# Will this change to a Trainium2 kernel pass its check?

The kernel runs 3 model parts in a row (vith, minicpm2, bitnet) on the 8 cores of one Trainium2 chip. It is written with Tile and Bass and kept as a source tree under src/, which a build step joins into one file. The check builds it, runs it in the instruction-level simulator with the race detector on, and compares the outputs with a reference. The source before the change passes.

## The change

~~~diff
--- a/src/common/attention.py
+++ b/src/common/attention.py
@@ -50,13 +50,19 @@
     def mix(u):
         for v in range(max(0, u - 1), u + 1):
             wait(pe, *stored[v])
-        free[u % 2] = mixes[u](banks.TURNS[u % 2])
+        pending.append((u % 2, mixes[u](banks.TURNS[u % 2])))
+    def take_mixes():
+        while pending:
+            slot, take = pending.pop()
+            free[slot] = take()
+    pending = []
     score(0)
     for step in range(n + 2):
         if step + 1 < n:
             score(step + 1)
         if step < n:
             peak(step)
+        take_mixes()
         yield
         if 0 <= step - 1 < n:
             turn(step - 1)
@@ -64,4 +70,5 @@
             store(step - 2)
             if step - 2 in mixes:
                 mix(step - 2)
+    take_mixes()
 
--- a/src/common/matmul.py
+++ b/src/common/matmul.py
@@ -22,6 +22,10 @@
         yield
     while filled:
         evacuate()
+def by(steps, stage):
+    for i, _ in enumerate(stage):
+        if i % steps == steps - 1:
+            yield
 def warm(k, bank, steps, count):
     for step in range(steps):
         for _ in range(count):
--- a/src/minicpm2/attention.py
+++ b/src/minicpm2/attention.py
@@ -21,8 +21,11 @@
         for c in range(last + 1):
             rows, lo = TILE_SIZES[c], max(0, TILE_STARTS[c] - part.first)
             mm = nc.tensor.matmul(ps[:, lo:], lhsT=sb["m_v"][0:rows, c, :], rhs=sb[f"m_pt{n}"][0:rows, j, c, lo:], start=c == 0, stop=c == last)
-        wait(nc.vector, k.pe, k.pe.mark(mm))
-        return k.dve, k.dve.mark(nc.vector.tensor_copy(sb[f"m_mix{2 if j == 2 else '01'}{n}"][row : row + DIM, :], ps))
+        done = k.pe.mark(mm)
+        def take():
+            wait(nc.vector, k.pe, done)
+            return k.dve, k.dve.mark(nc.vector.tensor_copy(sb[f"m_mix{2 if j == 2 else '01'}{n}"][row : row + DIM, :], ps))
+        return take
     return go
 def run(k, part, heads=range(HEADS)):
     sb, n = k.sb, part.name
--- a/src/schedule.py
+++ b/src/schedule.py
@@ -1,6 +1,6 @@
 from src.bitnet import cache as b_cache, down as b_down, mix as b_mix, mlp as b_mlp, norms as b_norms, oproj as b_oproj, qkv as b_qkv, rope as b_rope, scores as b_scores, tables as b_tables
 from src.common import banks, consts, vectors
-from src.common.matmul import warm
+from src.common.matmul import by, warm
 from src.common.parts import A, B, C, V0, V1
 from src.common.section import weave
 from src.minicpm2 import attention as m_attention, mlp as m_mlp, norms as m_norms, oproj as m_oproj, output as m_output, qkv as m_qkv, tables as m_tables
@@ -32,7 +32,7 @@
     weave(k, "b_tables", b_tables.build(k))
     k.stage = "v_attn"
     mixed = {}
-    weave(k, "v_attn", v_attention.run(k, mixed), (stream.beside(14, 3), 0, 1), (warm(k, banks.SUM, 10, 2), 0, 1), (v_oproj.run(k, V0, mixed=mixed), 6, 1))
+    weave(k, "v_attn", v_attention.run(k, mixed), (stream.beside(8, 2), 0, 1), (warm(k, banks.SUM, 10, 1), 0, 1), (by(3, v_oproj.run(k, V0, mixed=mixed)), 7, 1))
     v_oproj.share(k, V0)
     weave(k, "v_oproj1", v_oproj.run(k, V1, banks=banks.HIGH))
     v_oproj.share(k, V1)
@@ -42,11 +42,11 @@
     weave(k, "v_norm1", b_cache.turns(k, keys), (v_norms.second(k, V1), 2, 1), (m_mlp.clear(k), 7, 1))
     v_norms.share(k, V1)
     k.stage = "v_mlp"
-    weave(k, "v_up0", v_mlp.up(k, V0), (stream.beside(5), 0, 1))
-    weave(k, "v_down0", v_mlp.down(k, V0), (stream.beside(1), 0, 1))
+    weave(k, "v_up0", v_mlp.up(k, V0), (stream.beside(6), 0, 1))
+    weave(k, "v_down0", v_mlp.down(k, V0), (stream.beside(5), 0, 1))
     v_oproj.share(k, V0)
     weave(k, "v_up1", v_mlp.up(k, V1, banks=banks.HIGH[:2]))
-    weave(k, "v_down1", v_mlp.down(k, V1, every=5), (_v0_to_m(k), 1, 1), (stream.beside(3), 0, 1))
+    weave(k, "v_down1", v_mlp.down(k, V1, every=5), (_v0_to_m(k), 1, 1), (stream.beside(4), 0, 1))
     m_norms.share(k, A)
     m_norms.share(k, B)
     v_oproj.share(k, V1)
--- a/src/vith/attention.py
+++ b/src/vith/attention.py
@@ -11,9 +11,12 @@
         ps = k.bank(bank, DIM, part.count)
         for c in range(4):
             mm = pe.matmul(ps, lhsT=sb["v_v"][:, c, j * DIM : (j + 1) * DIM], rhs=sb[f"v_pt{n}"][:, j, c, :], start=c == 0, stop=c == 3)
-        wait(k.nc.vector, k.pe, k.pe.mark(mm))
-        mixed[n] = k.dve.mark(k.nc.vector.tensor_copy(sb[f"v_mix{n}"][:, j, :], ps))
-        return k.dve, mixed[n]
+        done = k.pe.mark(mm)
+        def take():
+            wait(k.nc.vector, k.pe, done)
+            mixed[n] = k.dve.mark(k.nc.vector.tensor_copy(sb[f"v_mix{n}"][:, j, :], ps))
+            return k.dve, mixed[n]
+        return take
     return go
 def run(k, mixed):
     units, mixes = [], {}
~~~

## Review

The diff moves the copy out of mix(u) in src/common/attention.py into take_mixes, which stands before the yield. The whole file before the change: what do free, stored, turn and score wait for, and where does the old mix stand against the yield?

~~~text
$ cat -n src/common/attention.py | sed -n '1,70p'
1	from src.common import banks
2	from src.common.hw import ALU, FN, X
3	from src.common.section import wait
4	RING = 3
5	def used_banks(units):
6	    return (*banks.SCORES[: len(units)], *banks.TURNS[: len(units)])
7	class Unit:
8	    def __init__(self, rows, keys, score, starts, store):
9	        self.rows, self.keys, self.score, self.starts, self.store = rows, keys, score, starts, store
10	def run(k, units, p_ring, stat, mixes, by_act):
11	    pe, dve, act = k.nc.tensor, k.nc.vector, k.nc.scalar
12	    n = len(units)
13	    scored, peaked, exped, normed, turned, stored = ({} for _ in range(6))
14	    free = {}
15	    ident = k.sb["ident"]
16	    def score(u):
17	        unit = units[u]
18	        if u - 3 in exped:
19	            wait(pe, k.act, exped[u - 3])
20	        scored[u] = k.pe.mark(unit.score(k.bank(banks.SCORES[u % 3], unit.rows, unit.keys)))
21	    def peak(u):
22	        unit, st = units[u], stat[0 : units[u].rows, u, :]
23	        ps = k.bank(banks.SCORES[u % 3], unit.rows, unit.keys)
24	        wait(dve, k.pe, scored[u])
25	        peaked[u] = k.dve.mark(dve.reduce_max(st[:, 0:1], ps, axis=X, negate=True))
26	        wait(act, k.dve, peaked[u])
27	        if u - RING in turned:
28	            wait(act, k.pe, turned[u - RING])
29	        p = p_ring[0 : unit.rows, u % RING, 0 : unit.keys]
30	        exped[u] = k.act.mark(act.activation(p, ps, FN.Exp, bias=st[:, 0:1], accum_out=st[:, 1:2]))
31	    def turn(u):
32	        unit, st = units[u], stat[0 : units[u].rows, u, :]
33	        p = p_ring[0 : unit.rows, u % RING, :]
34	        wait(dve, k.act, exped[u])
35	        wait(dve, k.dve, k.dve.mark(dve.reciprocal(st[:, 2:3], st[:, 1:2])))
36	        normed[u] = k.dve.mark(dve.tensor_scalar(p[:, 0 : unit.keys], p[:, 0 : unit.keys], st[:, 2:3], None, op0=ALU.mult))
37	        if u % 2 in free:
38	            wait(pe, *free[u % 2])
39	        wait(pe, k.dve, normed[u])
40	        ps = k.bank16(banks.TURNS[u % 2], 128, len(unit.starts) * unit.rows)
41	        for c, at in enumerate(unit.starts):
42	            tr = pe.transpose(ps[:, c * unit.rows : (c + 1) * unit.rows], p[:, at : at + 128], ident[0 : unit.rows, 0 : unit.rows])
43	        turned[u] = k.pe.mark(tr)
44	    def store(u):
45	        unit = units[u]
46	        src = k.bank16(banks.TURNS[u % 2], 128, len(unit.starts) * unit.rows).rearrange("p (c n) -> p c n", n=unit.rows)
47	        line, engine, copy = (k.act, act, act.copy) if by_act(u) else (k.dve, dve, dve.tensor_copy)
48	        wait(engine, k.pe, turned[u])
49	        stored[u] = free[u % 2] = (line, line.mark(copy(unit.store, src)))
50	    def mix(u):
51	        for v in range(max(0, u - 1), u + 1):
52	            wait(pe, *stored[v])
53	        free[u % 2] = mixes[u](banks.TURNS[u % 2])
54	    score(0)
55	    for step in range(n + 2):
56	        if step + 1 < n:
57	            score(step + 1)
58	        if step < n:
59	            peak(step)
60	        yield
61	        if 0 <= step - 1 < n:
62	            turn(step - 1)
63	        if 0 <= step - 2 < n:
64	            store(step - 2)
65	            if step - 2 in mixes:
66	                mix(step - 2)
~~~

Lines 50-66 show mix(u) setting free[u % 2] after turn and store, with no yield between it and the next score and peak, so take_mixes likely sets free before turn(u + 2) at line 38. Which callers hand in mixes, and which lines read mixed, v_mix or m_mix?

~~~text
$ grep -rnE 'attention\.run|attention import|mixes|mixed|v_mix|m_mix|TURNS|SCORES|HIGH|banks\.SUM|stream\.beside|weave\(|def weave|warm\(' src
src/minicpm2/output.py:13:    yield from residual.add(k, k.sb[f"m_x{n}"][:, t, :], rs, banks.SUM, scale=DAMP, copy16=k.sb[f"m_y{n}"][:, t, :], keep=False)
src/minicpm2/plan.py:52:        (f"m_mix01{_n}", (128, _p.count), BF16, _attn[0], _oproj),
src/minicpm2/plan.py:53:        (f"m_mix2{_n}", (128, _p.count), BF16, _attn[0], _oproj),
src/minicpm2/attention.py:25:        return k.dve, k.dve.mark(nc.vector.tensor_copy(sb[f"m_mix{2 if j == 2 else '01'}{n}"][row : row + DIM, :], ps))
src/minicpm2/attention.py:29:    units, mixes = [], {}
src/minicpm2/attention.py:35:        mixes[len(units) - 1] = _mix(k, part, j)
src/minicpm2/attention.py:37:        k.dve.mark(k.nc.vector.memset(sb[f"m_mix2{n}"][64:128, :], 0.0))
src/minicpm2/attention.py:38:    yield from attention.run(k, units, sb["m_p"], sb["m_stat"], mixes, by_act=lambda u: u % 2 == 0)
src/minicpm2/attention.py:43:        dve=[*banks, *names, *[f"m_mix{m}{n}" for m in ("01", "2") if set(heads) & ({0, 1} if m == "01" else {2})]],
src/minicpm2/norms.py:23:    x_at, _ = yield from residual.add(k, x, sb[f"m_rs{n}"][:], banks.SUM, scale=DAMP)
src/minicpm2/oproj.py:6:    w, mix = (sb["m_wo01"], sb["m_wo2"]), (sb[f"m_mix01{n}"], sb[f"m_mix2{n}"])
src/minicpm2/oproj.py:10:        2, banks, ["m_wo01", "m_wo2", f"m_mix01{n}", f"m_mix2{n}"],
src/schedule.py:12:    weave(k, "vectors_clear", vectors.clear(k))
src/schedule.py:16:    weave(k, "embed", embed.turn(k))
src/schedule.py:18:        weave(k, f"v_first{half.name}", v_norms.first(k, half))
src/schedule.py:23:    weave(k, "vectors", vectors.turn(k, 3))
src/schedule.py:25:        weave(k, f"v_bias{half.name}", v_norms.add_bias(k, half, "vith_b_o"))
src/schedule.py:26:    weave(k, "warm_start", warm(k, 3, 1, 8))
src/schedule.py:29:    weave(k, "v_qkv0", v_qkv.run(k, V0), (stream.beside(6), 0, 1))
src/schedule.py:30:    weave(k, "v_qkv1", v_qkv.run(k, V1), (stream.beside(6), 0, 1))
src/schedule.py:31:    weave(k, "m_tables", m_tables.turn(k))
src/schedule.py:32:    weave(k, "b_tables", b_tables.build(k))
src/schedule.py:34:    mixed = {}
src/schedule.py:35:    weave(k, "v_attn", v_attention.run(k, mixed), (stream.beside(14, 3), 0, 1), (warm(k, banks.SUM, 10, 2), 0, 1), (v_oproj.run(k, V0, mixed=mixed), 6, 1))
src/schedule.py:37:    weave(k, "v_oproj1", v_oproj.run(k, V1, banks=banks.HIGH))
src/schedule.py:39:    weave(k, "v_norm0", v_norms.second(k, V0))
src/schedule.py:42:    weave(k, "v_norm1", b_cache.turns(k, keys), (v_norms.second(k, V1), 2, 1), (m_mlp.clear(k), 7, 1))
src/schedule.py:45:    weave(k, "v_up0", v_mlp.up(k, V0), (stream.beside(5), 0, 1))
src/schedule.py:46:    weave(k, "v_down0", v_mlp.down(k, V0), (stream.beside(1), 0, 1))
src/schedule.py:48:    weave(k, "v_up1", v_mlp.up(k, V1, banks=banks.HIGH[:2]))
src/schedule.py:49:    weave(k, "v_down1", v_mlp.down(k, V1, every=5), (_v0_to_m(k), 1, 1), (stream.beside(3), 0, 1))
src/schedule.py:62:    weave(k, "m_qkva", warm(k, 3, 1, 8), (m_qkv.run(k, A), 0, 1), (m_norms.keep_input(k, A), 0, 1))
src/schedule.py:63:    weave(k, "m_attna", m_attention.run(k, A), (m_qkv.run(k, B), 0, 1), (stream.beside(8, 2), 0, 1), (v_output.turn(k, V0, (2, 2)), 0, 1))
src/schedule.py:65:    weave(k, "m_oproja", m_oproj.run(k, A))
src/schedule.py:67:    weave(k, "m_firstc", _v1_to_m(k), (m_norms.keep_input(k, B), 3, 1))
src/schedule.py:69:    weave(k, "m_attnb01", m_attention.run(k, B, (0, 1)), (m_norms.second(k, A), 3, 1), (m_norms.keep_input(k, C), 1, 1), (warm(k, 0, 6, 2), 0, 1))
src/schedule.py:71:    weave(k, "v_rows1", v_output.turn(k, V1, banks.TURNS))
src/schedule.py:73:    weave(k, "m_gatea", m_mlp.gate_up(k, A, every=12, lag=1), (m_attention.run(k, B, (2,)), 0, 1), (stream.beside(5), 0, 1))
src/schedule.py:74:    weave(k, "m_downa", m_mlp.down(k, A))
src/schedule.py:76:    weave(k, "m_oprojb", m_oproj.run(k, B, banks=banks.HIGH))
(95 lines in all)
~~~

The printed lines name two attention callers (the list was cut at 40 of 95) and mixed going to v_oproj at src/schedule.py:35. Hazards so far: v_oproj reads v_mix before mixed holds its last copy; freed banks; stream order. When does v_oproj.run read mixed?

~~~text
$ cat -n src/vith/oproj.py | sed -n '1,50p'
1	from src.common import exchange, partial
2	from src.common.banks import PRODUCTS
3	from src.common.section import wait
4	from src.vith.config import HEADS, TILES
5	def run(k, part, banks=PRODUCTS, mixed=None):
6	    sb, n = k.sb, part.name
7	    if mixed is not None:
8	        wait(k.nc.tensor, k.dve, mixed[n])
9	    yield from partial.project(
10	        k, part, sb[f"v_part{n}"][:], range(TILES),
11	        lambda s, m: sb["v_wo"][:, s, m * 128 : (m + 1) * 128], lambda s: sb[f"v_mix{n}"][:, s, :],
12	        HEADS, banks, ["v_wo", f"v_mix{n}"],
13	    )
14	def share(k, part):
15	    exchange.swap(k, k.sb[f"v_rs{part.name}"][:], k.sb[f"v_part{part.name}"][:])
~~~

The weave call at src/schedule.py:35 carries a start and a rate number for each stage; the diff changes the start of v_oproj from 6 to 7 and wraps its run in by(3). In src/common/section.py, imported by src/common/attention.py:3 for wait: what do the two numbers mean, and does wait record or skip anything?

~~~text
$ cat -n src/common/section.py | sed -n '1,60p'
1	from contextlib import contextmanager
2	SETS = 3
3	class Line:
4	    def __init__(self, tc, name):
5	        self.sem, self.count = tc.alloc_semaphore(name), 0
6	    def mark(self, inst):
7	        inst.then_inc(self.sem, 1)
8	        self.count += 1
9	        return self.count
10	def wait(engine, line, count):
11	    if count:
12	        engine.wait_ge(line.sem, count)
13	class Lines:
14	    def __init__(self, tc):
15	        self.sets = [{n: Line(tc, f"{n}{i}") for n in ("pe", "act", "dve", "pool")} for i in range(SETS)]
16	        self.turn = 0
17	    def next(self):
18	        self.turn += 1
19	        lines = self.sets[self.turn % SETS]
20	        for line in lines.values():
21	            line.count = 0
22	        return lines
23	@contextmanager
24	def section(k, name):
25	    lines = k.lines.next()
26	    k.pe, k.act, k.dve, k.pool = (lines[n] for n in ("pe", "act", "dve", "pool"))
27	    k.done = {}
28	    with k.tc.tile_critical(name=name, done=k.done):
29	        yield
30	        for line in lines.values():
31	            if line.count:
32	                k.done.setdefault((line.sem, line.count), [])
33	def weave(k, name, main, *others):
34	    with section(k, name):
35	        for i, _ in enumerate(main):
36	            for stage, first, every in others:
37	                if i >= first and (i - first) % every == 0:
38	                    next(stage, None)
39	        for stage, _, _ in others:
40	            for _ in stage:
41	                pass
~~~

The diff changes the numbers given to stream.beside in src/schedule.py at lines 35, 45, 46 and 49. In src/common/stream.py, the likely home of beside: what does each number mean, which pieces does it move, and what guards the memory that they land in?

~~~text
$ cat -n src/common/stream.py | sed -n '1,70p'
1	from src.common.section import section
2	RING = 6
3	class Load:
4	    def __init__(self, name, src, stage, view=lambda t: t[:], cut=1):
5	        self.name, self.src, self.stage, self.view, self.cut = name, src, stage, view, cut
6	    def pieces(self):
7	        return [(self, i) for i in range(self.cut)]
8	    def operands(self, k, i):
9	        dst, src = self.view(k.sb[self.name]), self.src(k)
10	        if self.cut == 1:
11	            return dst, src
12	        n = dst.shape[1]
13	        lo, hi = i * n // self.cut, (i + 1) * n // self.cut
14	        return dst[:, lo:hi], src[:, lo:hi]
15	class Stream:
16	    def __init__(self, k, loads, stages):
17	        self.k, self.stages = k, stages
18	        self.queue = [piece for load in loads for piece in load.pieces()]
19	        self.issued, self.counts = 0, {}
20	        self.ring = [k.tc.alloc_semaphore(f"load{i}") for i in range(RING)]
21	    def _issue(self):
22	        k, (load, i) = self.k, self.queue.pop(0)
23	        assert self.stages.index(load.stage) <= self.stages.index(k.stage), f"{load.name} is not due in {k.stage}"
24	        if self.counts.get("section") is not k.done:
25	            self.counts = {"section": k.done}
26	        slot = self.issued % RING
27	        sem, before = self.ring[slot], self.counts.get(slot, 0)
28	        if before:
29	            k.nc.sync.wait_ge(sem, before)
30	        dst, src = load.operands(k, i)
31	        k.nc.sync.dma_start(dst, src).then_inc(sem, 16)
32	        self.counts[slot] = before + 16
33	        k.done.setdefault((sem, before + 16), []).append(k.sb[load.name][:])
34	        self.issued += 1
35	    def now(self, count):
36	        for _ in range(count):
37	            with section(self.k, f"load_{self.issued}"):
38	                self._issue()
39	    def beside(self, count, each=1, behind="pe"):
40	        k = self.k
41	        line = getattr(k, behind)
42	        while not line.count:
43	            yield
44	        while count > 0:
45	            k.nc.sync.wait_ge(line.sem, line.count)
46	            for _ in range(min(each, count)):
47	                self._issue()
48	            count -= each
49	            yield
~~~

Line 22 of stream.py pops pieces from one queue in order, so the totals 14+5+1+3=23 and 8+6+5+4=23 agree after src/schedule.py:49, but pieces 9 to 14 leave v_attn. v_oproj waits once for mixed[n] at oproj.py:8. Which stages, sections and other stream calls stand around these lines in schedule.py?

~~~text
$ cat -n src/schedule.py | sed -n '8,66p'
8	STAGES = ["start", "v_qkv", "v_attn", "v_mlp", "m_ab", "m_c", "b_attn", "b_oproj", "b_mlp", "tail", "end"]
9	def _start(k, stream):
10	    embed.load(k)
11	    embed.load_vectors(k)
12	    weave(k, "vectors_clear", vectors.clear(k))
13	    consts.build(k)
14	    stream.now(3)
15	    vectors.load(k)
16	    weave(k, "embed", embed.turn(k))
17	    for half in (V0, V1):
18	        weave(k, f"v_first{half.name}", v_norms.first(k, half))
19	        v_norms.share(k, half)
20	    m_tables.load(k, k.nc.sync)
21	    b_tables.load(k, k.nc.sync)
22	    m_tables.build(k)
23	    weave(k, "vectors", vectors.turn(k, 3))
24	    for half in (V0, V1):
25	        weave(k, f"v_bias{half.name}", v_norms.add_bias(k, half, "vith_b_o"))
26	    weave(k, "warm_start", warm(k, 3, 1, 8))
27	def _vith(k, stream):
28	    k.stage = "v_qkv"
29	    weave(k, "v_qkv0", v_qkv.run(k, V0), (stream.beside(6), 0, 1))
30	    weave(k, "v_qkv1", v_qkv.run(k, V1), (stream.beside(6), 0, 1))
31	    weave(k, "m_tables", m_tables.turn(k))
32	    weave(k, "b_tables", b_tables.build(k))
33	    k.stage = "v_attn"
34	    mixed = {}
35	    weave(k, "v_attn", v_attention.run(k, mixed), (stream.beside(14, 3), 0, 1), (warm(k, banks.SUM, 10, 2), 0, 1), (v_oproj.run(k, V0, mixed=mixed), 6, 1))
36	    v_oproj.share(k, V0)
37	    weave(k, "v_oproj1", v_oproj.run(k, V1, banks=banks.HIGH))
38	    v_oproj.share(k, V1)
39	    weave(k, "v_norm0", v_norms.second(k, V0))
40	    v_norms.share(k, V0)
41	    keys = [(lo, min(60, lo + 8), (5, 6, 3, 4)[i % 4], i % 2 == 0) for i, lo in enumerate(range(0, 60, 8))]
42	    weave(k, "v_norm1", b_cache.turns(k, keys), (v_norms.second(k, V1), 2, 1), (m_mlp.clear(k), 7, 1))
43	    v_norms.share(k, V1)
44	    k.stage = "v_mlp"
45	    weave(k, "v_up0", v_mlp.up(k, V0), (stream.beside(5), 0, 1))
46	    weave(k, "v_down0", v_mlp.down(k, V0), (stream.beside(1), 0, 1))
47	    v_oproj.share(k, V0)
48	    weave(k, "v_up1", v_mlp.up(k, V1, banks=banks.HIGH[:2]))
49	    weave(k, "v_down1", v_mlp.down(k, V1, every=5), (_v0_to_m(k), 1, 1), (stream.beside(3), 0, 1))
50	    m_norms.share(k, A)
51	    m_norms.share(k, B)
52	    v_oproj.share(k, V1)
53	def _v0_to_m(k):
54	    yield from v_output.finish(k, V0)
55	    for part in (A, B):
56	        yield from m_norms.first(k, part, k.dve.count)
57	def _v1_to_m(k):
58	    yield from v_output.finish(k, V1)
59	    yield from m_norms.first(k, C, k.dve.count)
60	def _minicpm2(k, stream):
61	    k.stage = "m_ab"
62	    weave(k, "m_qkva", warm(k, 3, 1, 8), (m_qkv.run(k, A), 0, 1), (m_norms.keep_input(k, A), 0, 1))
63	    weave(k, "m_attna", m_attention.run(k, A), (m_qkv.run(k, B), 0, 1), (stream.beside(8, 2), 0, 1), (v_output.turn(k, V0, (2, 2)), 0, 1))
64	    v_output.store(k, V0)
65	    weave(k, "m_oproja", m_oproj.run(k, A))
66	    m_oproj.share(k, A)
~~~

src/common/stream.py:3 builds each load as Load(name, src, stage, view, cut), and line 23 checks its stage. The diff delays loads 9 to 14 of v_attn to v_up0. In which order do the loads stand, and with which cut?

~~~text
$ grep -rnE 'Load\(|Stream\(|stream\.now|LOADS|STAGES|SCORES *=|TURNS *=|PRODUCTS *=|HIGH *=|SUM *=|^ *SUM|HEADS *=' src
src/main.py:8:from src.schedule import STAGES, run
src/main.py:15:    arena = Arena(nc, consts.ENTRIES + vectors.ENTRIES + norm.ENTRIES + vith.ENTRIES + minicpm2.ENTRIES + bitnet.ENTRIES, STAGES)
src/main.py:20:        run(k, Stream(k, vith.LOADS + bitnet.KEYS + minicpm2.LOADS + bitnet.LOADS, STAGES))
src/minicpm2/config.py:5:HEADS = 3
src/minicpm2/plan.py:63:LOADS = [
src/minicpm2/plan.py:64:    Load("m_wqkv", _tiles("minicpm2_w_q", cols=slice(0, 128)), "v_qkv", _part(0, 128)),
src/minicpm2/plan.py:65:    Load("m_wqkv", _tiles("minicpm2_w_k"), "v_qkv", _part(128, 192)),
src/minicpm2/plan.py:66:    Load("m_wqkv", _tiles("minicpm2_w_q", cols=slice(128, 192)), "v_qkv", _part(192, 256)),
src/minicpm2/plan.py:67:    Load("m_wqkv", _tiles("minicpm2_w_v"), "v_qkv", _part(256, 320)),
src/minicpm2/plan.py:68:    Load("m_wo01", lambda k: k.ins["minicpm2_w_o"][0:128, :], "v_attn"),
src/minicpm2/plan.py:69:    Load("m_wo2", lambda k: k.ins["minicpm2_w_o"][128:192, :], "v_attn", lambda t: t[0:64, :]),
src/minicpm2/plan.py:70:    Load("m_wgate", _tiles("minicpm2_w_gate"), "v_attn", cut=4),
src/minicpm2/plan.py:71:    Load("m_wup", _tiles("minicpm2_w_up"), "v_attn", cut=4),
src/minicpm2/plan.py:72:    Load("m_wdown", lambda k: k.ins["minicpm2_w_down"][0:384, :].rearrange("(t p) m -> p t m", p=128), "v_attn", lambda t: t[:, 0:3, :], cut=3),
src/minicpm2/plan.py:73:    Load("m_wdown", lambda k: k.ins["minicpm2_w_down"][384:480, :], "v_attn", lambda t: t[32:128, 3, :]),
src/schedule.py:8:STAGES = ["start", "v_qkv", "v_attn", "v_mlp", "m_ab", "m_c", "b_attn", "b_oproj", "b_mlp", "tail", "end"]
src/schedule.py:14:    stream.now(3)
src/common/banks.py:1:PRODUCTS = (0, 1)
src/common/banks.py:3:HIGH = (3, 4, 5, 6)
src/common/banks.py:4:SUM = 2
src/common/banks.py:6:SCORES = (3, 4, 5)
src/common/banks.py:7:TURNS = (6, 7)
src/vith/config.py:4:HEADS = 2
src/vith/plan.py:47:LOADS = [
src/vith/plan.py:48:    Load("v_wv", _perm("vith_w_v"), "start"),
src/vith/plan.py:49:    Load("v_wq", _perm("vith_w_q"), "start"),
src/vith/plan.py:50:    Load("v_wk", _perm("vith_w_k"), "start"),
src/vith/plan.py:51:    Load("v_wo", _rows("vith_w_o", DIM), "start"),
src/vith/plan.py:52:    Load("v_wup", _rows("vith_w_up"), "start", cut=5),
src/vith/plan.py:53:    Load("v_wdown", _rows("vith_w_down"), "start", cut=5),
src/bitnet/config.py:9:HEADS = KV * GROUPS
src/bitnet/plan.py:56:KEYS = [Load("b_kraw", _pairs("bitnet_k_past"), "v_qkv", cut=6)]
src/bitnet/plan.py:57:LOADS = [
src/bitnet/plan.py:58:    Load("b_wqkv", _tiles("bitnet_w_q"), "m_ab", _part(0, Q_COLS), cut=5),
src/bitnet/plan.py:59:    Load("b_wqkv", _tiles("bitnet_w_k"), "m_ab", _part(Q_COLS, KV_END)),
src/bitnet/plan.py:60:    Load("b_wqkv", _tiles("bitnet_w_v"), "m_ab", _part(KV_END, QKV)),
src/bitnet/plan.py:61:    Load("b_v", _pairs("bitnet_v_past"), "m_ab", cut=6),
src/bitnet/plan.py:62:    Load("b_wo", _tiles("bitnet_w_o"), "b_attn", cut=5),
src/bitnet/plan.py:63:    Load("b_wgate", _tiles("bitnet_w_gate"), "b_oproj", cut=5),
src/bitnet/plan.py:64:    Load("b_wup", _tiles("bitnet_w_up"), "b_oproj", cut=5),
(41 lines in all)
~~~

Queue order from the plan lines: v_attn drops its last 6 of 14, which are the last m_wqkv piece, m_wo01, m_wo2 and three m_wgate pieces, and those now follow v_norm1. m_mlp.clear runs in v_norm1 (schedule.py:42), between old and new issue. What does clear write, and with which records?

~~~text
$ cat -n src/minicpm2/mlp.py | sed -n '1,60p'
1	from src.common import exchange, partial
2	from src.common.banks import PRODUCTS
3	from src.common.hw import ALU, FN, LN_EXP
4	from src.common.matmul import pipeline
5	from src.common.section import wait
6	from src.minicpm2.config import HID_STARTS, HID_TILES, TILES
7	def gate_up(k, part, lo=0, hi=HID_TILES, every=None, lag=0):
8	    nc, sb, n = k.nc, k.sb, part.name
9	    h = sb[f"m_hall{n}"][:].rearrange("p r (t n) -> p r t n", n=part.width)
10	    each = min(hi - lo, 512 // part.count // 2 * 2)
11	    jobs = [(m, w) for m in range(lo, hi, each) for w in ("m_wgate", "m_wup")]
12	    groups = [
13	        (128, part.count, [[(sb[w][:, t, at : at + 128], h[:, :, t, :]) for t in range(TILES)] for at in HID_STARTS[m : m + each]])
14	        for m, w in jobs
15	    ]
16	    size, gated, multiplied = each * part.count, {}, {}
17	    def take(g, ps, v):
18	        m, w = jobs[g]
19	        gate = sb["m_gate"][:, 0:size]
20	        if w == "m_wgate":
21	            if m == lo:
22	                nc.scalar.preload_act_table_set("silu_and_others")
23	            wait(nc.scalar, k.pe, v)
24	            wait(nc.scalar, k.dve, multiplied.get(m - each, 0))
25	            gated[m] = k.act.mark(nc.scalar.activation(gate, ps, FN.Silu))
26	            if m + each == hi:
27	                nc.scalar.preload_act_table_set(LN_EXP)
28	            return k.act, gated[m]
29	        wait(nc.vector, k.act, gated[m])
30	        wait(nc.vector, k.pe, v)
31	        out = sb[f"m_hid{n}"][:, m : m + each, :].rearrange("p t n -> p (t n)")
32	        multiplied[m] = k.dve.mark(nc.vector.tensor_tensor(out, gate, ps, op=ALU.mult))
33	        return k.dve, multiplied[m]
34	    yield from pipeline(k, groups, PRODUCTS, take, every, lag)
35	    k.finish(pe=[*PRODUCTS, "m_wgate", "m_wup", f"m_hall{n}"], act=[*PRODUCTS, "m_gate"], dve=[*PRODUCTS, "m_gate", f"m_hid{n}"])
36	def halves(first):
37	    return range(0, TILES // 2) if first else range(TILES // 2, TILES)
38	def clear(k):
39	    k.dve.mark(k.nc.vector.memset(k.sb["m_wdown"][0:32, HID_TILES - 1, :], 0.0))
40	    k.dve.mark(k.nc.vector.memset(k.sb["m_wo2"][64:128, :], 0.0))
41	    k.finish(dve=["m_wdown", "m_wo2"])
42	    yield
43	def down(k, part, every=None, banks=PRODUCTS, half=None):
44	    sb, n = k.sb, part.name
45	    tiles = range(TILES) if half is None else halves(half)
46	    yield from partial.project(
47	        k, part, sb[f"m_part{n}"][:], tiles,
48	        lambda s, m: sb["m_wdown"][:, s, m * 128 : (m + 1) * 128], lambda s: sb[f"m_hid{n}"][:, s, :],
49	        HID_TILES, banks, ["m_wdown", f"m_hid{n}"], every,
50	    )
51	def share_half(k, part, first):
52	    t = halves(first)
53	    cols = slice(t[0] * part.width, (t[-1] + 1) * part.width)
54	    exchange.swap(k, k.sb[f"m_rs{part.name}"][:, :, cols], k.sb[f"m_part{part.name}"][:, :, cols])
~~~

schedule.py:35 shows v_oproj entering at main step 6 before the change, and 7 in threes after it. The diff sets mixed[n] inside take in src/vith/attention.py. How many units come before the last V0 mix, and which tiles and banks does the end of run record for the dve line?

~~~text
$ cat -n src/vith/attention.py | sed -n '1,50p'
1	from src.common import attention
2	from src.common.hw import TOKENS
3	from src.common.parts import HALVES
4	from src.common.section import wait
5	from src.vith.config import DIM, HEADS
6	def _score(k, j, at):
7	    return lambda ps: k.nc.tensor.matmul(ps, lhsT=k.sb["v_q"][:, j, at : at + 128], rhs=k.sb["v_k"][:, j, :], start=True, stop=True)
8	def _mix(k, part, j, mixed):
9	    sb, pe, n = k.sb, k.nc.tensor, part.name
10	    def go(bank):
11	        ps = k.bank(bank, DIM, part.count)
12	        for c in range(4):
13	            mm = pe.matmul(ps, lhsT=sb["v_v"][:, c, j * DIM : (j + 1) * DIM], rhs=sb[f"v_pt{n}"][:, j, c, :], start=c == 0, stop=c == 3)
14	        wait(k.nc.vector, k.pe, k.pe.mark(mm))
15	        mixed[n] = k.dve.mark(k.nc.vector.tensor_copy(sb[f"v_mix{n}"][:, j, :], ps))
16	        return k.dve, mixed[n]
17	    return go
18	def run(k, mixed):
19	    units, mixes = [], {}
20	    for part in HALVES:
21	        for j in range(HEADS):
22	            for i in range(2):
23	                store = k.sb[f"v_pt{part.name}"][:, j, :, i * 128 : (i + 1) * 128]
24	                units.append(attention.Unit(128, TOKENS, _score(k, j, part.first + i * 128), range(0, TOKENS, 128), store))
25	            mixes[len(units) - 1] = _mix(k, part, j, mixed)
26	    yield from attention.run(k, units, k.sb["v_p"], k.sb["v_stat"], mixes, by_act=lambda u: u % 2 == 0)
27	    used, names = attention.used_banks(units), ["v_pt0", "v_pt1", "v_p", "v_stat"]
28	    k.finish(pe=[*used, *names, "v_q", "v_k", "v_v", "ident"], act=[*used, *names], dve=[*used, *names, "v_mix0", "v_mix1"])
29	    yield
~~~

The diff's matmul.py hunk adds by() after a loop that ends in evacuate, and warm's count falls from 2 to 1. Which waits does the loop in src/common/matmul.py place around its banks, and does warm with one matmul a step still record its bank?

~~~text
$ cat -n src/common/matmul.py | sed -n '1,45p'
1	from src.common.section import wait
2	def pipeline(k, groups, banks, take, every=None, lag=0):
3	    assert lag < len(banks)
4	    pe, free, filled, issued = k.nc.tensor, {}, [], 0
5	    def evacuate():
6	        g, ps, count = filled.pop(0)
7	        free[banks[g % len(banks)]] = take(g, ps, count)
8	    for g, (rows, cols, products) in enumerate(groups):
9	        bank = banks[g % len(banks)]
10	        if bank in free:
11	            wait(pe, *free[bank])
12	        ps = k.bank(bank, rows, cols * len(products))
13	        for i, steps in enumerate(products):
14	            for s, (lhsT, rhs) in enumerate(steps):
15	                mm = pe.matmul(ps[:, i * cols : (i + 1) * cols], lhsT=lhsT, rhs=rhs, start=s == 0, stop=s == len(steps) - 1)
16	                issued += 1
17	                if every and issued % every == 0 and (s < len(steps) - 1 or i < len(products) - 1):
18	                    yield
19	        filled.append((g, ps, k.pe.mark(mm)))
20	        if len(filled) > lag:
21	            evacuate()
22	        yield
23	    while filled:
24	        evacuate()
25	def warm(k, bank, steps, count):
26	    for step in range(steps):
27	        for _ in range(count):
28	            mm = k.nc.tensor.matmul(k.bank(bank, 128, 512), lhsT=k.sb["ident"][:], rhs=k.sb["filler"][:], start=True, stop=True)
29	        k.pe.mark(mm)
30	        if step == steps - 1:
31	            k.finish(pe=[bank, "ident", "filler"])
32	        yield
~~~

Lines 39-40 of minicpm2/mlp.py clear rows 0:32 of the last tile of m_wdown and rows 64:128 of m_wo2, disjoint from plan.py:69 and 72-73; mixed["0"] likely comes with unit 3. Bank 2 is recorded at matmul.py:31. Open: section ends and memory placement. Which lines define k.finish, Arena and the m_ entries moved by the later loads?

~~~text
$ grep -rnE 'def finish|setdefault\(|class Arena|self\.(stages|places|spans|offset|alive)|alloc_|tile_pool|tc\.tile|\(f?"(m_wqkv|m_wo01|m_wo2|m_wgate|m_wup|m_wdown|b_kraw|v_wup|v_wdown|v_wo|v_mix.*|v_part.*)", \(|^_[a-z]+ *=|^_[a-z]+, ' src
src/minicpm2/output.py:10:def finish(k, part, half=None):
src/minicpm2/plan.py:11:    ("m_wqkv", (128, TILES, PARTS), BF16, "v_qkv", "m_c"),
src/minicpm2/plan.py:12:    ("m_wo01", (128, WIDTH), BF16, "v_attn", "b_mlp"),
src/minicpm2/plan.py:13:    ("m_wo2", (128, WIDTH), BF16, "v_attn", "b_mlp"),
src/minicpm2/plan.py:14:    ("m_wgate", (128, TILES, HIDDEN), BF16, "v_attn", "tail"),
src/minicpm2/plan.py:15:    ("m_wup", (128, TILES, HIDDEN), BF16, "v_attn", "tail"),
src/minicpm2/plan.py:16:    ("m_wdown", (128, HID_TILES, WIDTH), BF16, "v_attn", "tail"),
src/common/section.py:5:        self.sem, self.count = tc.alloc_semaphore(name), 0
src/common/section.py:28:    with k.tc.tile_critical(name=name, done=k.done):
src/common/section.py:32:                k.done.setdefault((line.sem, line.count), [])
src/common/arena.py:35:class Arena:
src/common/arena.py:40:        self.slab = nc.alloc_sbuf_tensor("arena", [128, (top - nc.sbuf_base) // 2], BF16)
src/common/arena.py:41:        self.sb = {e[0]: nc.alloc_sbuf_tensor_at(e[0], list(e[1]), e[2], offset=at[e[0]]) for e in entries}
src/common/arena.py:43:        self.banks = [nc.alloc_psum_tensor(f"bank{i}", [128, 512], F32) for i in range(8)]
src/common/stream.py:17:        self.k, self.stages = k, stages
src/common/stream.py:20:        self.ring = [k.tc.alloc_semaphore(f"load{i}") for i in range(RING)]
src/common/stream.py:23:        assert self.stages.index(load.stage) <= self.stages.index(k.stage), f"{load.name} is not due in {k.stage}"
src/common/stream.py:33:        k.done.setdefault((sem, before + 16), []).append(k.sb[load.name][:])
src/common/vectors.py:19:    rows, sp, landed = k.sb["vec_rows"], k.nc.sync, k.tc.alloc_semaphore("vectors")
src/common/vectors.py:21:    with k.tc.tile_critical(name="vectors_load", done=done):
src/common/kernel.py:14:    def finish(self, **used):
src/common/kernel.py:18:            listed = self.done.setdefault((line.sem, line.count), [])
src/vith/output.py:6:def finish(k, part):
src/vith/plan.py:15:    ("v_wo", (DIM, HEADS, WIDTH), BF16, "start", "v_attn"),
src/vith/plan.py:16:    ("v_wup", (128, TILES, HIDDEN), BF16, "start", "v_mlp"),
src/vith/plan.py:17:    ("v_wdown", (128, HID_TILES, WIDTH), BF16, "start", "v_mlp"),
src/vith/plan.py:37:        (f"v_mix{_n}", (DIM, HEADS, _p.count), BF16, "v_attn", "v_attn"),
src/vith/plan.py:38:        (f"v_part{_n}", (128, CORES, TILES * _w), BF16, "v_attn", "v_mlp" if _p is V0 else "m_ab"),
src/bitnet/plan.py:10:    ("b_kraw", (128, PAIRS, DIM), BF16, "v_qkv", "v_mlp"),
~~~

Load slots now run 23-28 in v_up0 and 29-33 in v_down0, so slots 5,0,1,2,3 (mod 6) recur in adjacent sections, as slots 3-8 and 9-14 did in v_qkv0 and v_qkv1. What do the pages say of tile_critical and its done map?

~~~text
$ grep -rnE 'tile_critical|done=|done map|alloc_semaphore' docs
(library or docs, not printed)
~~~

The src lines show static placement in arena.py:35-43, and the m_ weights live from v_attn or earlier. Of a section with done=, the docs page on Tile says that its values are counted from entry, so that several sections can use one semaphore, and that a tile listed under more than one key is done with once every one of them is reached. Unread: partial.project, kernel.py:14-18 and Tile's section code. Does the changed kernel pass the check?

## Verdict

1. The change delays the mix copies, runs v_oproj in threes from step 7, and moves six loads out of v_attn.
2. TURNS banks: mix(u) ends step u+2. take_mixes sets free[u % 2] in step u+3, before turn(u+2) waits on it (attention.py:37-38). No yield lies between mix and take. The last take precedes finish (vith/attention.py:28).
3. v_mix: two heads of two units put the last V0 mix at unit 3 (vith/attention.py:20-25). Its take precedes yield 6, and v_oproj waits for mixed from step 7 (oproj.py:8). From yield 6 on, mixed holds its final count for V0.
4. Deadlock: each wait in the lines read names a count that was already marked, so no cycle shows there.
5. Loads: the order is kept and 14+5+1+3 = 8+6+5+4 = 23. The six b_kraw pieces are still issued by the end of v_attn, before b_cache: the first in v_qkv1, the others in v_attn. The moved pieces are m_ weights, and m_qkva starts after line 49. Their places are reserved from v_attn or earlier (plan.py:11-16).
6. m_mlp.clear now precedes the m_wo2 load, but rows 64:128 and 0:64 are disjoint.
7. Slots 5,0,1,2,3 recur in adjacent sections. The page on Tile counts from section entry, and v_qkv0 and v_qkv1 share slots alike; Tile's code was not read, so this risk weighs most and is likely harmless.
8. Open: partial.project's evacuation and records under by(3) were not read; by only drops yields, so a fault is unlikely.

Forecast: passes.

## The check

~~~text
tile_stack_vith_minicpm2_bitnet.py: 50 modules, 1744 lines
Relative error of output 0 in the simulator: 3.357e-03
Relative error of output 1 in the simulator: 3.805e-03
Relative error of output 2 in the simulator: 6.495e-03
1 passed
~~~

## What the pass rests on

The check passed with the largest relative error 6.495e-03, so the answer held; partial.project and kernel.py stay unread. The candidate is take_mixes standing before turn, which sets free and puts the copy ahead of normed on DVE. Do bank and bank16 in src/common/kernel.py give the same PSUM bytes through different tensors?

~~~text
$ cat -n src/common/kernel.py | sed -n '1,30p'
1	from src.common.hw import BF16
2	from src.common.section import Lines
3	class Kernel:
4	    def __init__(self, tc, ins, outs, arena):
5	        self.tc, self.nc, self.ins, self.outs = tc, tc.nc, ins, outs
6	        self.sb, self.banks = arena, arena.banks
7	        self.lines = Lines(tc)
8	        self.dram = {}
9	    def bank(self, i, rows, cols, row0=0, col0=0):
10	        return self.banks[i][row0 : row0 + rows, col0 : col0 + cols]
11	    def bank16(self, i, rows, cols, row0=0, col0=0):
12	        view = self.banks[i][row0 : row0 + rows, :].bitcast(BF16)
13	        return view[:, col0 : col0 + cols]
14	    def finish(self, **used):
15	        for name, things in used.items():
16	            line = getattr(self, name)
17	            assert line.count, name
18	            listed = self.done.setdefault((line.sem, line.count), [])
19	            listed.extend((self.banks[t] if isinstance(t, int) else self.sb[t])[:] for t in things)
20	    def named(self, *aps):
21	        return [self.sb.name_of[ap.tensor.name] for ap in aps]
~~~

An earlier grep shows src/common/arena.py placing each entry at an offset (line 41) and allocating eight PSUM banks (line 43); kernel.py:12 takes the bf16 view by a bitcast. The candidate break lets transposes land in a bank before the mix copy reads it. How does arena.py build its banks, and is a second tensor laid over them?

~~~text
$ cat -n src/common/arena.py | sed -n '30,60p'
30	        else:
31	            return out, max(hi for _, hi, _, _ in placed)
32	        queue.remove(name)
33	        queue.insert(max(0, len(out) // 2), name)
34	    raise AssertionError(f"{name}: no room for {size} bytes")
35	class Arena:
36	    def __init__(self, nc, entries, stages):
37	        base = -(-nc.sbuf_base // ALIGN) * ALIGN
38	        at, top = lay(entries, stages, base, nc.sbuf_usable_end - SPARE)
39	        print(f"SBUF plan: {top - base} bytes from {base} of {nc.sbuf_usable_end}")
40	        self.slab = nc.alloc_sbuf_tensor("arena", [128, (top - nc.sbuf_base) // 2], BF16)
41	        self.sb = {e[0]: nc.alloc_sbuf_tensor_at(e[0], list(e[1]), e[2], offset=at[e[0]]) for e in entries}
42	        self.name_of = {t.name: n for n, t in self.sb.items()}
43	        self.banks = [nc.alloc_psum_tensor(f"bank{i}", [128, 512], F32) for i in range(8)]
44	    def __getitem__(self, name):
45	        return self.sb[name]
~~~

kernel.py:9-13 shows bank16 as a bitcast of the same bank tensor, and arena.py:43 makes each bank once, so transposes and mixes share one tensor. With take_mixes after turn, the transposes of unit u+2 would be issued without the copy of mix u ahead of them. Does the race detector report that bank?

The call of take_mixes before the yield, and so before turn(step - 1), sets free for the bank and puts the mix copy ahead of the normalisation on DVE. turn(u + 2) waits on PE for both. If the call stands after turn, PE waits for the store of unit u and for normed[u + 2], neither of which lies behind the copy of mix u. The transposes can then overwrite the TURNS bank while DVE reads it, which should give a data race. mixed is still set before step 7.

~~~diff
--- a/src/common/attention.py
+++ b/src/common/attention.py
@@ -62,10 +62,10 @@
             score(step + 1)
         if step < n:
             peak(step)
-        take_mixes()
         yield
         if 0 <= step - 1 < n:
             turn(step - 1)
+        take_mixes()
         if 0 <= step - 2 < n:
             store(step - 2)
             if step - 2 in mixes:
~~~

The simulator's race detector should stop the run with a RaceCondition on bank 6 or 7, likely bank 7 in v_attn, between a PE transpose of a later unit and the DVE copy of a mix.

~~~text
tile_stack_vith_minicpm2_bitnet.py: 50 modules, 1744 lines
E   concourse.bass_interp.WorkerRaceCondition: Worker process crashed during simulation: 1 (exit code 1), 2 (exit code 1), 3 (exit code 1), 4 (exit code 1), 5 (exit code 1), 6 (exit code 1), 7 (exit code 1), 8 (exit code 1)
E   Worker 1 raised bass_rust.PsumBankConflict: PSUM bank conflict (core 0): DVE READ(bank7) and the earlier PE WRITE(bank7) both use PSUM bank 7, partitions 0-31, and nothing orders them: the earlier instruction is PE instruction #236 and engine DVE is only synchronized with PE instructions through #230. Two engines may not access one 2048-byte PSUM bank within the same 32-partition quadrant at the same time, reads included and whether or not their bytes overlap (here partitions 0-127 on PE and 0-79 on DVE): the bank is one single-ported RAM per partition and the hardware does not arbitrate. On trn2 the NEFF runs to completion and NRT reports TRAINIUM_NC_ERROR_TYPE_PSUM_COLLISION (NRT_EXEC_COMPLETED_WITH_ERR, code 1004), a colliding read can return corrupted data and a colliding Activation or DVE write is mostly dropped; measured for every pairing of a PE write, an Activation read or write and a DVE read or write in one block, clean across quadrants and across banks. Order the two with a semaphore wait, or put them on different banks. (neuron-cc's scheduler fences such pairs, in a p
E   Prior Instruction I-839 :  PE Matmult out=[dt.bfloat16@bank7_set+384:[[1024, 128], [1, 128]]] in=[dt.bfloat16@timed_kernel/ident_94_set:[[128, 128], [1, 128]], dt.bfloat16@timed_kernel/v_p_136_set+384:[[1536, 128], [1, 128]]] start_tensor_calc=True stop_tensor_calc=True is_transpose=True tile_size=(128, 128) tile_position=(0, 0)  update:S[pe1]++1 layer=timed_kernel
E   Current Instruction I-841 : DVE TensorCopy wait:S[pe1]>=22 out=[dt.bfloat16@timed_kernel/v_mix0_143_set:[[512, 80], [1, 256]]] in=[dt.float32@bank7_set:[[512, 80], [1, 256]]]  update:S[dve1]++1 layer=timed_kernel
E   Prior WRITE AP: PhysicalAccessPattern(ap=[[1024, 128], [1, 128]], offset=384, dtype=dt.bfloat16, dynamic_ap_info=None, memref='bank7', memsetref='bank7_set', shape_register=None, bass_ap=None)
E   Current READ AP: PhysicalAccessPattern(ap=[[512, 80], [1, 256]], offset=0, dtype=dt.float32, dynamic_ap_info=None, memref='bank7', memsetref='bank7_set', shape_register=None, bass_ap=None)
E   Prior Instruction Traceback:
E     File "test_sim_stack_vith_minicpm2_bitnet.py", line 1161, in test_tile_stack_vith_minicpm2_bitnet
E       _rtest()
E     File "test_sim_stack_vith_minicpm2_bitnet.py", line 867, in test_tile_stack_vith_minicpm2_bitnet
E       _ret = tile_stack_vith_minicpm2_bitnet_kernel(tc, ins, outs)
E     File "src/main.py:20, in tile_stack_vith_minicpm2_bitnet_kernel
E       schedule__run(k, common_stream__Stream(k, vith_plan__LOADS + bitnet_plan__KEYS + minicpm2_plan__LOADS + bitnet_plan__LOADS, schedule__STAGES))
E     File "src/schedule.py:135, in schedule__run
E       schedule___vith(k, stream)
E     File "src/schedule.py:35, in schedule___vith
E       common_section__weave(k, "v_attn", vith_attention__run(k, mixed), (stream.beside(8, 2), 0, 1), (common_matmul__warm(k, common_banks__SUM, 10, 1), 0, 1), (common_matmul__by(3, vith_oproj__run(k, common_parts__V0, mixed=mixed)), 7, 1))
E     File "src/common/section.py:35, in common_section__weave
E       for i, _ in enumerate(main):
E     File "src/vith/attention.py:29, in vith_attention__run
E       yield from common_attention__run(k, units, k.sb["v_p"], k.sb["v_stat"], mixes, by_act=lambda u: u % 2 == 0)
E     File "src/common/attention.py:67, in common_attention__run
E       turn(step - 1)
E     File "src/common/attention.py:42, in turn
E       tr = pe.transpose(ps[:, c * unit.rows : (c + 1) * unit.rows], p[:, at : at + 128], ident[0 : unit.rows, 0 : unit.rows])
E   Current Instruction Traceback:
E     File "test_sim_stack_vith_minicpm2_bitnet.py", line 1161, in test_tile_stack_vith_minicpm2_bitnet
E       _rtest()
E     File "test_sim_stack_vith_minicpm2_bitnet.py", line 867, in test_tile_stack_vith_minicpm2_bitnet
E       _ret = tile_stack_vith_minicpm2_bitnet_kernel(tc, ins, outs)
E     File "src/main.py:20, in tile_stack_vith_minicpm2_bitnet_kernel
E       schedule__run(k, common_stream__Stream(k, vith_plan__LOADS + bitnet_plan__KEYS + minicpm2_plan__LOADS + bitnet_plan__LOADS, schedule__STAGES))
E     File "src/schedule.py:135, in schedule__run
E       schedule___vith(k, stream)
E     File "src/schedule.py:35, in schedule___vith
E       common_section__weave(k, "v_attn", vith_attention__run(k, mixed), (stream.beside(8, 2), 0, 1), (common_matmul__warm(k, common_banks__SUM, 10, 1), 0, 1), (common_matmul__by(3, vith_oproj__run(k, common_parts__V0, mixed=mixed)), 7, 1))
E     File "src/common/section.py:35, in common_section__weave
E       for i, _ in enumerate(main):
E     File "src/vith/attention.py:29, in vith_attention__run
E       yield from common_attention__run(k, units, k.sb["v_p"], k.sb["v_stat"], mixes, by_act=lambda u: u % 2 == 0)
...
E       free[slot] = take()
E     File "src/vith/attention.py:17, in take
E       mixed[n] = k.dve.mark(k.nc.vector.tensor_copy(sb[f"v_mix{n}"][:, j, :], ps))
E   (The other workers' errors are in this exception's `raised`, and on stderr.)
1 failed
~~~

## Why

In the changed src/common/attention.py, the loop calls take_mixes before its yield, so the copy of mix(u) is issued on DVE, and free set to it, before turn(u + 2) reuses that bank in TURNS. PE waits there for free and for normed, which DVE issues after the copy. With the call moved behind turn, the run failed in v_attn on bank7: worker 1 raised PsumBankConflict, since nothing ordered a PE transpose and the DVE copy into v_mix0. The move took the copy out of both waits at once, so the runs do not isolate either; the load order and by(3) were the same in both runs.

In these runs the kernel passed with each mix copy issued before the next turn on its bank, and failed with the copy issued after that turn.

Read before the verdict: src/common/attention.py:1-70, src/vith/oproj.py:1-50, src/common/section.py:1-60, src/common/stream.py:1-70, src/schedule.py:8-66, src/minicpm2/mlp.py:1-60, src/vith/attention.py:1-50, src/common/matmul.py:1-45.
